# Will this change to a Trainium2 kernel pass its check?

The kernel runs 3 model parts in a row (nomic, lumina, bloom560) on the 8 cores of one Trainium2 chip. It is written with Tile and Bass and kept as a source tree under src/, which a build step joins into one file. The check builds it, runs it in the instruction-level simulator with the race detector on, and compares the outputs with a reference. The source before the change passes.

## The change

~~~diff
--- a/src/lumina/bound.py
+++ b/src/lumina/bound.py
@@ -11,15 +11,18 @@
     return [(core.t["l_gains"][:, i, :], core.ins[f"lumina_g_{n}n"].unsqueeze(0)) for i, n in enumerate("qk")]
 def stretch(core):
     t, v = core.t, core.nc.vector
-    core.stream.need(v, "l_tables", "params")
+    core.stream.need(v, "l_tables")
     flat = t["l_cs"][:, :, :, :].rearrange("p n b c -> p n (b c)")
-    bound.stretch(core, t["l_bound"]["columns"][:, 0:1], t["l_nat"][:, 0:2, :], flat[:, 0, :], flat[:, 1, :])
+    core.l_stretched = bound.stretch(core, t["l_bound"]["columns"][:, 0:1], t["l_nat"][:, 0:2, :], flat[:, 0, :], flat[:, 1, :])
+def lengths(core):
+    t, v = core.t, core.nc.vector
+    core.stream.need(v, "params")
     core.dve.by(v.tensor_mul(t["l_squares"][:, :, :], t["l_gains"][:, :, :], t["l_gains"][:, :, :])).wait(v)
     core.dve.by(v.tensor_reduce(t["l_lengths"][:, :], t["l_squares"][:, :, :], mybir.AxisListType.X, mybir.AluOpType.max)).wait(v)
-    return core.dve.by(v.tensor_scalar_mul(t["l_lengths"][:, :], t["l_lengths"][:, :], float(E)))
-def decide(core, bank, ready):
+    core.dve.by(v.tensor_scalar_mul(t["l_lengths"][:, :], t["l_lengths"][:, :], float(E)))
+def decide(core, bank):
     t = core.t["l_bound"]
-    bound.across(core, t, bank, 1, [ready])
+    bound.across(core, t, bank, 1, [core.l_stretched])
     lengths = core.t["l_lengths"]
     return bound.decide(core, t, t["tops"][:, 0:1], lengths[:, 0:1], lengths[:, 1:2])
 
--- a/src/lumina/ffn.py
+++ b/src/lumina/ffn.py
@@ -53,10 +53,10 @@
         dests.append((core.t["l_hidb"][:, m, :], lambda view: view[:, PAIR:PAIR + NEXT]))
     return units.lhsT("g", m), units.lhsT("u", m), dests
 FIRST = (4, 5, 0, 1)
-def first(core, units, ready, came, next_came):
+def first(core, units, ready, came, joined):
     t = core.t
-    parts = [(marks, [t[name][:, k, :] for k in range(KD)], columns, tiles) for marks, name, columns, tiles in (
-        (ready, "l_h2T_own", BLOCK, range(4)), ((came,), "l_h2T", BLOCK, range(4)), ((next_came,), "l_h2b", NEXT, range(2, 4)))]
+    parts = [(marks, [rhs[:, k, :] for k in range(KD)], rhs.shape[2], tiles) for marks, rhs, tiles in (
+        (ready, t["l_h2T_own"], range(4)), ((came,), t["l_h2T"], range(2)), ((joined,), t["l_H"][:, :, BLOCK:], range(2, 4)))]
     first_tiles(core, core.banks.ring(*TURNED, *OUT), [_tile(core, units, m) for m in FIRST], parts, core.l_silu)
     _spent(core, units, 2)
     _spent(core, units, 0)
--- a/src/lumina/flow.py
+++ b/src/lumina/flow.py
@@ -71,9 +71,8 @@
     b_att.loads(core)
     b_cache.projections(core, [*core.now(), y_came.left])
     l_ffn.start(core)
-    l_ffn.first(core, core.l_units, marks, came, next_came)
+    l_ffn.first(core, core.l_units, marks, came, joined)
     x2_came = l_out.share_x2(core, exchange)
-    joined.wait(pe)
     l_ffn.hidden(core, core.l_units, range(2, EARLY))
     parts_came = l_ffn.early(core, exchange, core.dve.mark())
     core.stream.quiet(parts_came)
--- a/src/lumina/fold.py
+++ b/src/lumina/fold.py
@@ -5,9 +5,9 @@
 from src.lumina.config import KD, KX
 PARTS = ((slice(0, 2), PAIR, 0), (slice(0, 2), SINGLE, 256), (slice(2, 3), slice(0, 192), 384))
 class Fold:
-    FIRST = 5
+    FIRST = 7
     def __init__(self, core):
-        self.core = core
+        self.core, self.done = core, 0
         self.ring = Ring(Slot(core.t["l_fold"][:, i, :, :]) for i in range(2))
     def between(self, m):
         core = self.core
@@ -15,9 +15,14 @@
             core.mod_ready = mod.vectors(core, self.came)
             for eng in (core.nc.scalar, core.nc.vector):
                 core.stream.need(eng, "l_wraw")
-        if 0 < m - self.FIRST <= KX:
-            self._weights(m - self.FIRST - 1)
-    def _weights(self, k):
+        elif m > self.FIRST:
+            self._weights()
+    def rest(self):
+        while self.done < KX:
+            self._weights()
+    def _weights(self):
+        k = self.done
+        self.done += 1
         core, t, v = self.core, self.core.t, self.core.nc.vector
         raw, plus = t["l_wraw"], t["l_plus"]
         tmp = self.ring.next()
--- a/src/lumina/inputs.py
+++ b/src/lumina/inputs.py
@@ -9,7 +9,7 @@
         p.halves(name, ins[f"lumina_g_{low}n"], ins[f"lumina_g_{high}n"])
 def tables(core):
     blocks = [((core.pid + s % 2) & 1) * 4 + xored(core.pid >> 1, s // 2) for s in range(8)]
-    core.stream.group("l_tables", [(core.t["l_cs"][:, n, s, :], core.ins[name][bass.ds(block * 128, 128), :])
+    core.stream.group("l_tables", [(core.t["l_cs"][16 * s:16 * (s + 1), n, :, :], core.ins[name][bass.ds(block * 128, 128), :].rearrange("(q j) c -> q j c", j=8))
                                    for s, block in enumerate(blocks) for n, name in enumerate(("lumina_cos", "lumina_sin"))])
 def modulation(core, firsts):
     view = core.ins["lumina_w_mod"].rearrange("(k p) c -> p k c", p=128)
--- a/src/lumina/prep.py
+++ b/src/lumina/prep.py
@@ -9,16 +9,18 @@
             out = t["l_nat"][:, :, 128 * n + 64 * r:128 * n + 64 * (r + 1)].rearrange("p b (c two) -> p b c two", two=2)
             mark = core.dve.by(v.tensor_copy(out, t["l_cs"][:, n, :, :].unsqueeze(3).to_broadcast([128, T // 128, 32, 2])))
     return mark
-def turn(core, ring, ready):
-    t, pe = core.t, core.nc.tensor
-    ready.wait(pe)
+def turn(core, ring):
+    t, pe, turned = core.t, core.nc.tensor, []
+    core.l_spread.wait(pe)
     for half in range(2):
         bank = ring.next()
         ps = half_words(bank.take(pe))
         moves = [(ps[:, 128 * (4 * n + i):128 * (4 * n + i + 1)], t["l_nat"][:, 4 * half + i, 128 * n:128 * (n + 1)])
                  for n in range(2) for i in range(4)]
-        done = core.pe.by(transposes(core, moves))
-        out = t["l_tabT"][:, :, 512 * half:512 * (half + 1)]
-        bank.give(core.on_act(out, ps.rearrange("p (n c) -> p n c", n=2), "Copy", (done,)))
-    return core.act.mark()
+        turned.append((bank, ps, core.pe.by(transposes(core, moves))))
+    return turned
+def keep(core, turned):
+    tab = core.t["l_tabT"][:, :, :].rearrange("p n (c j) -> p n j c", j=8)
+    for half, (bank, ps, done) in enumerate(turned):
+        bank.give(core.on_act(tab[:, :, 4 * half:4 * (half + 1), :], ps.rearrange("p (n j c) -> p n j c", n=2, j=4), "Copy", (done,)))
 
--- a/src/nomic/flow.py
+++ b/src/nomic/flow.py
@@ -32,6 +32,7 @@
 def bulk(core, came):
     core.stream.quiet(came)
     n_in.late(core)
+    l_in.tables(core)
 def small(core):
     for name in ("g_a", "b_a"):
         core.params.vector(f"n_{name}", core.ins[f"nomic_{name}"])
@@ -92,18 +93,22 @@
     small(core)
     l_in.modulation(core, (0, 4))
     att.guard(fork, [])
+    l_bound.stretch(core)
+    core.l_stretched.wait(v)
+    core.l_spread = l_prep.spread(core)
     arrived = n_att.send(core, exchange, att.run(n_att.UNITS, [valued], on_dve=range(4)))
     core.stream.quiet(arrived[-1])
     l_in.modulation(core, (8,))
-    l_in.projections(core)
     tiles = n_out.begin(core, arrived)
     core.params.turn(core.banks.slot[4])
     core.params.ready.wait(act)
     scond = l_mod.condition(core)
     core.pin_table()
     tiles = n_out.project(core, tiles, arrived)
+    turned = l_prep.turn(core, core.banks.ring(6, 7))
     marks = n_out.normalize(core, tiles)
     came = n_out.send(core, exchange, marks)
+    l_prep.keep(core, turned)
     core.l_units = l_ffn.Units(core)
     x1 = n_out.natural(core)
     fold = l_fold.Fold(core)
@@ -111,31 +116,26 @@
         columns = bank.view[:, UNIT:]
         fold.came = l_mod.share(core, exchange, bank, columns, l_mod.matvec(core, columns, scond))
         core.stream.quiet(came)
-        l_in.tables(core)
+        l_in.projections(core)
         core.stream.quiet(fold.came)
         n_in.down(core, free)
-        core.l_units.fetch([("d", 0), ("d", 1), ("g", 1)], core.now())
+        core.l_units.fetch([("d", 0), ("d", 1), ("g", 0)], core.now())
     def between(m):
         fold.between(m)
-        if m == 8:
-            core.l_bounded = l_bound.stretch(core)
-            core.l_bounded.wait(v)
-            core.l_spread = l_prep.spread(core)
-        if m == 10:
-            l_prep.turn(core, core.banks.ring(0, 1), core.l_spread)
-        if m == 11:
-            core.l_bounded = l_bound.decide(core, core.banks.slot[2], core.l_bounded)
+        if m == 5:
+            l_bound.lengths(core)
+        if m == 6:
+            core.l_bounded = l_bound.decide(core, core.banks.slot[2])
     hid = n_ffn.hidden(core, marks, came, modulate, between)
     b_cache.load_keys(core, [core.pe.mark()])
     fed = core.pe.mark()
     main_came = n_ffn.sibling(core, exchange, hid)
+    fold.rest()
     core.stream.quiet(main_came)
     core.l_units.load(2, [fed])
     core.pin_table()
     x1.wait(pe)
     y_main = n_fin.normalize(core, 0, MAIN, "main", *n_ffn.own(core, "main", main_came))
-    banks = core.banks.ring(0, 1, 2, 3)
-    turned = [b_cache.turn(core, banks, 4, True)]
     xn = l_hand.normalize(core, y_main)
     rest_came = n_ffn.share_rests(core, exchange, n_ffn.rests(core))
     l_fold.biases(core)
@@ -143,8 +143,9 @@
     near = l_hand.share_near(core, exchange, own)
     far = l_hand.share_far(core, exchange, near)
     l_fold.keep_biases(core)
-    for i, two in enumerate((5, 6, 7, 3, 2, 1, 0)):
-        turned.append(b_cache.turn(core, banks, two, i % 3 == 1))
+    banks, turned = core.banks.ring(0, 1, 2, 3), []
+    for i, two in enumerate((4, 5, 6, 7, 3, 2, 1, 0)):
+        turned.append(b_cache.turn(core, banks, two, i % 3 == 2))
         if i < 6:
             l_fold.gate_row(core, i)
         if i == 3:
--- a/src/nomic/out_proj.py
+++ b/src/nomic/out_proj.py
@@ -35,7 +35,7 @@
     moved = scales(core, mo, few, EPS, stats(core, mo, few, halves, done))
     agg = stats(core, big, MAIN, *tiles[1])
     ready = [[scaled(core, mo, few, t[f"n_xhat_{rest}"][0:few, HALF * j:HALF * (j + 1)], halves[j], moved, True) for j in range(2)]]
-    core.warm(core.banks.slot[6], 4)
+    core.warm(core.banks.slot[4], 2)
     moved, halves = scales(core, big, MAIN, EPS, agg), tiles[1][0]
     ready.append([scaled(core, big, MAIN, t[f"n_xhat_{main}"][:, HALF * j:HALF * (j + 1)], halves[j], moved, j) for j in range(2)])
     for n in range(2):
@@ -45,11 +45,12 @@
     ps = [half_words(b.take(pe))[:, 0:KD // 2 * BLOCK].rearrange("p (k c) -> p k c", c=BLOCK) for b in banks]
     for (rows, at, name), marks in zip(ROWS, ready):
         for j in range(2):
-            core.warm(core.banks.slot[6], name == "main" and j == 0)
+            core.warm(core.banks.slot[0], 2 * (name == "main" and j == 0))
             marks[j].wait(pe)
             turned = core.pe.by(transposes(core, [(ps[k % 2][:, k // 2, at:at + rows], t[f"n_xhat_{name}"][0:rows, 128 * k:128 * (k + 1)])
                                                   for k in range(KD // 2 * j, KD // 2 * (j + 1))]))
     turned.wait(v)
+    core.warm(core.banks.slot[0], 3)
     marks = []
     for k in range(KD):
         out, gain, bias = t["n_x1T"][:, 0, k, :], core.params.col("n_g_a", k), core.params.col("n_b_a", k)
~~~

## Review

The diff moves l_bound.stretch, l_prep.turn, l_in.tables and l_in.projections to other points of src/nomic/flow.py. This read is to show the order around those hunks: which banks, engines and marks stand before and after each moved statement?

~~~text
$ cat -n src/nomic/flow.py | sed -n '75,154p'
75	        if i % 2 == 0:
76	            n_qkv.value(core, vring, next(tiles))
77	        lengths.sums(1)
78	    n_qkv.value(core, vring, next(tiles))
79	    lengths.sums()
80	    longest = lengths.longest()
81	    turned = rope.flush()
82	    n_qkv.value(core, vring, next(tiles))
83	    decided = n_bound.decide(core, core.banks.slot[6], [longest])
84	    for kt in tiles:
85	        valued = n_qkv.value(core, vring, kt)
86	    turned.wait(pe)
87	    came.left.wait(v)
88	    core.padded.wait(pe)
89	    fork = Fork(core, core.t["n_bound"]["flag"][:, :], [decided])
90	    free = [*core.now(), came.left]
91	    n_in.up(core, free)
92	    small(core)
93	    l_in.modulation(core, (0, 4))
94	    att.guard(fork, [])
95	    arrived = n_att.send(core, exchange, att.run(n_att.UNITS, [valued], on_dve=range(4)))
96	    core.stream.quiet(arrived[-1])
97	    l_in.modulation(core, (8,))
98	    l_in.projections(core)
99	    tiles = n_out.begin(core, arrived)
100	    core.params.turn(core.banks.slot[4])
101	    core.params.ready.wait(act)
102	    scond = l_mod.condition(core)
103	    core.pin_table()
104	    tiles = n_out.project(core, tiles, arrived)
105	    marks = n_out.normalize(core, tiles)
106	    came = n_out.send(core, exchange, marks)
107	    core.l_units = l_ffn.Units(core)
108	    x1 = n_out.natural(core)
109	    fold = l_fold.Fold(core)
110	    def modulate(bank):
111	        columns = bank.view[:, UNIT:]
112	        fold.came = l_mod.share(core, exchange, bank, columns, l_mod.matvec(core, columns, scond))
113	        core.stream.quiet(came)
114	        l_in.tables(core)
115	        core.stream.quiet(fold.came)
116	        n_in.down(core, free)
117	        core.l_units.fetch([("d", 0), ("d", 1), ("g", 1)], core.now())
118	    def between(m):
119	        fold.between(m)
120	        if m == 8:
121	            core.l_bounded = l_bound.stretch(core)
122	            core.l_bounded.wait(v)
123	            core.l_spread = l_prep.spread(core)
124	        if m == 10:
125	            l_prep.turn(core, core.banks.ring(0, 1), core.l_spread)
126	        if m == 11:
127	            core.l_bounded = l_bound.decide(core, core.banks.slot[2], core.l_bounded)
128	    hid = n_ffn.hidden(core, marks, came, modulate, between)
129	    b_cache.load_keys(core, [core.pe.mark()])
130	    fed = core.pe.mark()
131	    main_came = n_ffn.sibling(core, exchange, hid)
132	    core.stream.quiet(main_came)
133	    core.l_units.load(2, [fed])
134	    core.pin_table()
135	    x1.wait(pe)
136	    y_main = n_fin.normalize(core, 0, MAIN, "main", *n_ffn.own(core, "main", main_came))
137	    banks = core.banks.ring(0, 1, 2, 3)
138	    turned = [b_cache.turn(core, banks, 4, True)]
139	    xn = l_hand.normalize(core, y_main)
140	    rest_came = n_ffn.share_rests(core, exchange, n_ffn.rests(core))
141	    l_fold.biases(core)
142	    own = l_hand.turn(core, (core.banks.slot[4], core.banks.slot[5]), xn)
143	    near = l_hand.share_near(core, exchange, own)
144	    far = l_hand.share_far(core, exchange, near)
145	    l_fold.keep_biases(core)
146	    for i, two in enumerate((5, 6, 7, 3, 2, 1, 0)):
147	        turned.append(b_cache.turn(core, banks, two, i % 3 == 1))
148	        if i < 6:
149	            l_fold.gate_row(core, i)
150	        if i == 3:
151	            y_rest = n_fin.normalize(core, 1, REST, "rest", *n_ffn.own_rest(core, rest_came))
152	    core.kt_ready = turned[-4:]
153	    rest_came.left.wait(v)
154	    lefts = [main_came.left, rest_came.left, *(m.left for m in arrived)]
~~~

The lines show l_in.tables moving from inside modulate (line 114) to bulk, and the stretch and spread from between(8) to before n_att.send at line 95. Where are the moved tiles l_cs, l_nat, l_bound, l_tabT, l_gains and l_wraw placed, and which lines write or read them?

~~~text
$ grep -rnE 'l_cs|l_nat|l_tabT|l_bound"|l_squares|l_lengths|l_gains|l_wraw|l_plus|l_fold"|l_h2b|l_H"|l_h2T|l_spread|Fold\(|l_stretched' src
src/nomic/flow.py:109:    fold = l_fold.Fold(core)
src/nomic/flow.py:123:            core.l_spread = l_prep.spread(core)
src/nomic/flow.py:125:            l_prep.turn(core, core.banks.ring(0, 1), core.l_spread)
src/lumina/flow.py:19:    fork = Fork(core, core.t["l_bound"]["flag"][:, :], [core.l_bounded])
src/lumina/inputs.py:12:    core.stream.group("l_tables", [(core.t["l_cs"][:, n, s, :], core.ins[name][bass.ds(block * 128, 128), :])
src/lumina/inputs.py:20:        core.stream.load("l_wraw", core.t["l_wraw"][:, i, :, :], core.ins[f"lumina_w_{n}"].rearrange("(k p) c -> p k c", p=128))
src/lumina/bound.py:6:    core.t["l_bound"] = bound.place(region, "l_bound")
src/lumina/bound.py:7:    region.take("l_gains", [1, 2, E], BF16)
src/lumina/bound.py:8:    region.take("l_squares", [1, 2, E], F32)
src/lumina/bound.py:9:    region.take("l_lengths", [1, 2], F32)
src/lumina/bound.py:11:    return [(core.t["l_gains"][:, i, :], core.ins[f"lumina_g_{n}n"].unsqueeze(0)) for i, n in enumerate("qk")]
src/lumina/bound.py:15:    flat = t["l_cs"][:, :, :, :].rearrange("p n b c -> p n (b c)")
src/lumina/bound.py:16:    bound.stretch(core, t["l_bound"]["columns"][:, 0:1], t["l_nat"][:, 0:2, :], flat[:, 0, :], flat[:, 1, :])
src/lumina/bound.py:17:    core.dve.by(v.tensor_mul(t["l_squares"][:, :, :], t["l_gains"][:, :, :], t["l_gains"][:, :, :])).wait(v)
src/lumina/bound.py:18:    core.dve.by(v.tensor_reduce(t["l_lengths"][:, :], t["l_squares"][:, :, :], mybir.AxisListType.X, mybir.AluOpType.max)).wait(v)
src/lumina/bound.py:19:    return core.dve.by(v.tensor_scalar_mul(t["l_lengths"][:, :], t["l_lengths"][:, :], float(E)))
src/lumina/bound.py:21:    t = core.t["l_bound"]
src/lumina/bound.py:23:    lengths = core.t["l_lengths"]
src/lumina/plan.py:16:    Region(core, P, P_FOLDED, (N_PREP, N_FFN)).take("l_wraw", [128, 3, KD, 64 * HEADS], BF16)
src/lumina/plan.py:19:    low.take("l_cs", [128, 2, T // 128, 32], BF16)
src/lumina/plan.py:21:    e.take("l_nat", [128, T // 128, 256], BF16, (N_PREP, N_FFN))
src/lumina/plan.py:24:    e.take("l_tabT", [128, 2, T], BF16)
src/lumina/plan.py:26:    Region(core, P_WORK, S, (N_FFN, N_FFN)).take("l_fold", [128, 2, 3, 64 * HEADS], F32)
src/lumina/plan.py:36:    o.take("l_h2T_own", [128, KD, BLOCK], BF16, (L_OUT, L_FFN))
src/lumina/plan.py:38:    e.take("l_h2b", [128, KD, NEXT], BF16)
src/lumina/plan.py:43:    e.take("l_h2b_own", [128, KD, NEXT], BF16)
src/lumina/plan.py:52:    s.take("l_plus", [128, 2, KD], F32)
src/lumina/plan.py:71:    b.take("l_h2T", [128, KD, BLOCK], BF16)
src/lumina/plan.py:72:    b.take("l_H", [128, KD, PAIR + NEXT], BF16)
src/lumina/mod.py:25:        core.dve.by(v.tensor_scalar_add(t["l_plus"][:, i, :], flat[:, KD * j:KD * (j + 1)], 1.0))
src/lumina/fold.py:11:        self.ring = Ring(Slot(core.t["l_fold"][:, i, :, :]) for i in range(2))
src/lumina/fold.py:17:                core.stream.need(eng, "l_wraw")
src/lumina/fold.py:22:        raw, plus = t["l_wraw"], t["l_plus"]
src/lumina/fold.py:34:    raw, mod0 = t["l_wraw"], t["l_modb"]
src/lumina/fold.py:35:    core.stream.need(pe, "l_wraw")
src/lumina/ffn.py:59:        (ready, "l_h2T_own", BLOCK, range(4)), ((came,), "l_h2T", BLOCK, range(4)), ((next_came,), "l_h2b", NEXT, range(2, 4)))]
src/lumina/ffn.py:68:        mark = tile(core, gate, up, [t["l_H"][:, k, 0:width] for k in range(KD)], width, core.l_silu, dests, between)
src/lumina/out_proj.py:56:            out, gain, bias = t["l_h2T_own"][:, k, :], t["l_plus"][:, 1, k:k + 1], flat[:, 3 * KD + k:3 * KD + k + 1]
src/lumina/out_proj.py:69:    came = exchange.post("l_h2T", lambda r: [(r ^ 1, t["l_h2T"][:, :, :], t["l_h2T_own"][:, :, :])], last)
src/lumina/out_proj.py:72:    narrow = core.dve.by(v.tensor_copy(t["l_h2b_own"][:, :, :], t["l_h2T_own"][:, :, 0:NEXT]))
(49 lines in all)
~~~

src/lumina/plan.py places l_cs at line 19 without phases of its own, l_nat at line 21 with phases (N_PREP, N_FFN), l_tabT at line 24, l_wraw at line 16 and l_fold at line 26; src/lumina/bound.py places l_bound and l_gains at lines 6 and 7. What addresses and phases do the regions low and e there have?

~~~text
$ cat -n src/lumina/plan.py | sed -n '1,75p'
1	from src.common.arena import Region
2	from src.common.core import BF16, F32
3	from src.common.layout import END, F1, F2, FFN_STATE, KEYS, P, P_FOLDED, P_MOD, P_TABLES, P_WORK, S, W, WO
4	from src.common.norms import Moments
5	from src.common.stages import L_ATT, L_FFN, L_FIN, L_OUT, L_QKV, N_ATT, N_FFN, N_FIN, N_OUT, N_PREP, N_QKV
6	from src.lumina import bound
7	from src.lumina.config import BLOCK, D, EARLY, FT, HEADS, KD, KX, MODS, NEXT, PAIR, T
8	def place(core, low):
9	    w = Region(core, W, W + 9 * 6144, None)
10	    for i, first in enumerate((N_FFN, N_FFN, N_FIN, N_FIN, N_FIN, N_FIN, N_FFN, L_QKV, L_QKV)):
11	        w.take(f"l_kept{i}" if i < 2 else f"l_unit{i - 2}", [128, 3072], BF16, (first, L_FFN))
12	    w = Region(core, FFN_STATE + 18432, F2, (L_FFN, L_FFN))
13	    for i in range(7, 10):
14	        w.take(f"l_unit{i}", [128, 3072], BF16)
15	    Region(core, WO, F2, (L_QKV, L_OUT)).take("l_wo", [128, KD, D], BF16)
16	    Region(core, P, P_FOLDED, (N_PREP, N_FFN)).take("l_wraw", [128, 3, KD, 64 * HEADS], BF16)
17	    Region(core, P_FOLDED, P_MOD, (N_FFN, L_QKV)).take("l_wf", [128, KX, 3 * 64 * HEADS], BF16)
18	    Region(core, P_MOD, P_TABLES, (N_PREP, N_OUT)).take("l_wmod", [128, KD, MODS * 128], BF16)
19	    low.take("l_cs", [128, 2, T // 128, 32], BF16)
20	    e = Region(core, P_TABLES, S, (N_PREP, N_ATT))
21	    e.take("l_nat", [128, T // 128, 256], BF16, (N_PREP, N_FFN))
22	    Region(core, P_TABLES, S, (N_FIN, L_ATT)).take("l_m2", [128, D], BF16)
23	    e.life = (N_QKV, L_QKV)
24	    e.take("l_tabT", [128, 2, T], BF16)
25	    low.take("l_m5", [128, D], BF16)
26	    Region(core, P_WORK, S, (N_FFN, N_FFN)).take("l_fold", [128, 2, 3, 64 * HEADS], F32)
27	    Region(core, P_WORK, S, (N_FIN, N_FIN)).take("l_xn", [128, D // 2], BF16)
28	    Region(core, P_MOD, P_WORK, (N_FIN, L_QKV)).take("l_xnT", [128, 8, KX, BLOCK], BF16)
29	    core.t["l_rope_at"] = Region(core, P_WORK, P_TABLES, (L_QKV, L_QKV))
30	    at = W + 9 * 6144, F1 + 6144, P_WORK, P_WORK + 3072, P_WORK + 9216
31	    *core.t["l_probs_at"], core.t["l_sums_at"] = [Region(core, a, a + 2048, (L_ATT, L_ATT)) for a in at]
32	    o = Region(core, P_WORK, P_WORK + 10400, (L_OUT, L_OUT))
33	    o.take("l_xn2", [128, D], BF16)
34	    o.at += 3072
35	    Region(core, o.at, S, (L_FIN, L_FIN)).take("l_gated_y", [128, 512], F32)
36	    o.take("l_h2T_own", [128, KD, BLOCK], BF16, (L_OUT, L_FFN))
37	    e = Region(core, P + 16384, P_WORK, (L_OUT, L_FIN))
38	    e.take("l_h2b", [128, KD, NEXT], BF16)
39	    e.take("l_x2b", [128, 8, NEXT], F32)
40	    e.take("l_bparts", [128, 1024], BF16)
41	    e.take("b_oparts", [128, 1024], BF16)
42	    e.take("l_x2b_own", [128, 8, NEXT], F32)
43	    e.take("l_h2b_own", [128, KD, NEXT], BF16)
44	    e.life = (L_FFN, L_FIN)
45	    e.take("l_hidb", [128, EARLY, NEXT], BF16)
46	    e.take("l_silu", [128, 2, PAIR + NEXT], BF16)
47	    core.t["spare"] = e
48	    s = Region(core, S, END, (N_PREP, L_FIN))
49	    s.take("l_scond", [128, KD], BF16)
50	    s.take("l_modc", [128, MODS], F32)
51	    s.take("l_modT", [128, 8, MODS], F32)
52	    s.take("l_plus", [128, 2, KD], F32)
53	    s.take("l_modb", [128, 8 * MODS], BF16)
54	    s.take("l_bias", [128, 2, 3], F32)
55	    s.take("l_vbias", [1, 64 * HEADS], BF16)
56	    s.take("l_ones", [1, 128], BF16)
57	    core.t["l_mo"] = [Moments(s, f"l_mo{i}", 4) for i in range(2)]
58	    core.t["small"] = s
59	    bound.place(core, s)
60	    a = Region(core, F2, P, (L_QKV, L_ATT))
61	    a.take("l_KT", [128, HEADS, T], BF16)
62	    a.take("l_QT", [128, HEADS, T], BF16)
63	    a.take("l_V", [128, T // 128, HEADS, 128], BF16)
64	    a.life = (L_ATT, L_OUT)
65	    a.take("l_mixA", [128, T], BF16)
66	    a.take("l_mixB", [64, T], BF16)
67	    Region(core, F1 + 3072, WO, (L_QKV, L_OUT)).take("l_mixT", [128, KD, BLOCK], BF16)
68	    b = Region(core, F2, P, (L_OUT, L_FIN))
69	    b.take("l_x2", [128, D], F32)
70	    b.life = (L_OUT, L_FFN)
71	    b.take("l_h2T", [128, KD, BLOCK], BF16)
72	    b.take("l_H", [128, KD, PAIR + NEXT], BF16)
73	    g = Region(core, FFN_STATE, FFN_STATE + 18432, (L_FFN, L_FIN))
74	    g.take("l_rs", [128, D], BF16)
75	    g.take("l_y", [128, D], BF16)
~~~

src/lumina/plan.py gives l_nat and l_tabT consecutive places from P_TABLES, l_nat for N_PREP to N_FFN, and puts l_kept0, l_kept1 and l_unit0 to l_unit6 at W; the region low comes as an argument, so its address is still open. The diff changes the unit fetched in nomic/flow.py to g 0 and the parts of first: what does Units in src/lumina/ffn.py hold, and in which slot and order?

~~~text
$ cat -n src/lumina/ffn.py | sed -n '1,80p'
1	from concourse import bass
2	from src.common.exchange import parts_to_all
3	from src.common.glu import copy_out, first_tiles, tile, two_halves
4	from src.common.mm import accumulate
5	from src.common.sems import Ring, Slot
6	from src.common.topology import NEAR
7	from src.lumina.config import BLOCK, EARLY, FT, KD, NEXT, PAIR
8	from src.lumina.out_proj import OUT, TURNED
9	class Units:
10	    def __init__(self, core):
11	        t = core.t
12	        self.core, self.view, self.slot = core, {}, {}
13	        ring = [Slot(t[f"l_unit{i}"]) for i in range(10)]
14	        first = [("g", 2), ("u", 2), ("g", 0), ("u", 0), ("g", 1), ("u", 1)]
15	        self.order = first + [(n, j) for j in range(3, FT // 2) for n in "gu"] + [("d", j) for j in range(2, FT // 2)]
16	        self.place = {unit: ring[i % 10] for i, unit in enumerate(self.order)} | {("d", i): Slot(t[f"l_kept{i}"]) for i in range(2)}
17	    def load(self, count, after=()):
18	        units = self.order[:count]
19	        self.fetch(units, after)
20	    def fetch(self, units, after=()):
21	        first = ((self.core.pid >> 1) & 3) * 2
22	        for name, j in units:
23	            slot = self.place[name, j]
24	            at = ((first + j) & 7) * 256
25	            if name == "d":
26	                view = slot.view[:, :].rearrange("p (k c) -> p k c", k=2)
27	                src = self.core.ins["lumina_w_down"][bass.ds(at, 256), :].rearrange("(k p) c -> p k c", p=128)
28	            else:
29	                view = slot.view[:, :].rearrange("p (k c) -> p k c", k=KD)
30	                src = self.core.ins["lumina_w_gate" if name == "g" else "lumina_w_up"].rearrange("(k p) c -> p k c", p=128)[:, :, bass.ds(at, 256)]
31	            self.core.stream.load(f"l_{name}{j}", view, src, [*slot.owed, *after])
32	            self.view[name, j], self.slot[name, j] = view, slot
33	            if (name, j) in self.order:
34	                self.order.remove((name, j))
35	    def lhsT(self, name, m):
36	        if m % 2 == 0:
37	            self.core.stream.need(self.core.nc.tensor, f"l_{name}{m // 2}")
38	        return [self.view[name, m // 2][:, k, 128 * (m % 2):128 * (m % 2 + 1)] for k in range(KD)]
39	def start(core):
40	    t = core.t
41	    core.glu_banks = core.banks.ring(4, 5, 6, 7)
42	    core.l_silu = Ring(Slot(t["l_silu"][:, i, :]) for i in range(2))
43	    core.l_gated_y = Slot(t["l_gated_y"])
44	    core.l_down, core.side = core.banks.ring(0, 1, 4, 5), core.banks.ring(2, 3)
45	def _spent(core, units, j, load=True):
46	    for name in "gu":
47	        units.slot[name, j].give(core.pe.mark())
48	    if load:
49	        units.load(2)
50	def _tile(core, units, m):
51	    dests = [(core.t["l_hidT"][:, m, :], lambda view: view[:, 0:PAIR])]
52	    if m < EARLY:
53	        dests.append((core.t["l_hidb"][:, m, :], lambda view: view[:, PAIR:PAIR + NEXT]))
54	    return units.lhsT("g", m), units.lhsT("u", m), dests
55	FIRST = (4, 5, 0, 1)
56	def first(core, units, ready, came, next_came):
57	    t = core.t
58	    parts = [(marks, [t[name][:, k, :] for k in range(KD)], columns, tiles) for marks, name, columns, tiles in (
59	        (ready, "l_h2T_own", BLOCK, range(4)), ((came,), "l_h2T", BLOCK, range(4)), ((next_came,), "l_h2b", NEXT, range(2, 4)))]
60	    first_tiles(core, core.banks.ring(*TURNED, *OUT), [_tile(core, units, m) for m in FIRST], parts, core.l_silu)
61	    _spent(core, units, 2)
62	    _spent(core, units, 0)
63	def hidden(core, units, tiles, between=lambda: None):
64	    t = core.t
65	    for m in tiles:
66	        gate, up, dests = _tile(core, units, m)
67	        width = PAIR + NEXT if m < EARLY else PAIR
68	        mark = tile(core, gate, up, [t["l_H"][:, k, 0:width] for k in range(KD)], width, core.l_silu, dests, between)
69	        if m % 2:
70	            _spent(core, units, m // 2, m >= EARLY)
71	    return mark
72	def early(core, exchange, ready):
73	    t, pe = core.t, core.nc.tensor
74	    ready.wait(pe)
75	    core.stream.need(pe, "l_d0", "l_d1")
76	    units = core.l_units.view
77	    mark = two_halves(core, core.side.next(), NEXT, [t["l_hidb"][:, m, :] for m in range(EARLY)],
78	                      lambda cols: [units["d", m // 2][:, m % 2, cols] for m in range(EARLY)], t["l_bparts"][0:NEXT, :], t["l_m5"])
79	    return exchange.post("l_bparts", parts_to_all(t["l_bparts"], NEXT), [mark])
80	PIECES = ((0, 256), (256, 256), (512, 256), (768, 256), (1024, 256), (1280, 128), (1408, 128))
~~~

src/lumina/ffn.py:14-16 put g 0 in l_unit2 and g 1 in l_unit4; src/lumina/plan.py:10-11 start l_unit2 at N_FIN and l_unit4 at N_FFN, so the new fetch writes W + 4*6144 in the nomic FFN. Which other tiles lie in W, and where do l_tables' region low, S, P_TABLES and the stages come from?

~~~text
$ grep -rnE 'Region\(core, W\b|\bW \+|\bW, |\blow\b|^(W|P|S|F1|F2|WO|END|FFN_STATE|P_[A-Z]+|KEYS|W_[A-Z]+)\b.*=|N_PREP.*=|"n_unit|take\(f"n_|units\.load|units\.fetch|glu\.|def (load|quiet|need|group)\b' src
src/schedule.py:34:    region = Region(core, LOW, W, (N_PREP, END))
src/common/params.py:16:    def halves(self, name, low, high):
src/common/params.py:18:        if low is high:
src/common/params.py:19:            self.pairs.append((row.rearrange("o (a b) -> o a b", a=2), low.unsqueeze(0).unsqueeze(0).to_broadcast([1, 2, 64])))
src/common/params.py:21:            self.pairs += [(row[:, 0:64], low.unsqueeze(0)), (row[:, 64:128], high.unsqueeze(0))]
src/common/params.py:24:    def load(self, others=()):
src/common/stages.py:1:(N_PREP, N_QKV, N_ATT, N_OUT, N_FFN, N_FIN, L_QKV, L_ATT, L_OUT, L_FFN, L_FIN, B_ATT, B_FFN, END) = range(14)
src/common/stream.py:6:    def load(self, name, out, in_, after=()):
src/common/stream.py:15:    def group(self, name, pairs):
src/common/stream.py:21:    def quiet(self, *posts):
src/common/stream.py:23:    def need(self, eng, *names):
src/common/consts.py:36:def load(core, region, epsilons, early):
src/common/layout.py:1:LOW, W, A, F1, WO, F2, P, S, END = 16512, 26624, 70400, 101248, 109568, 146432, 169728, 226304, 229368
src/common/layout.py:2:P_FOLDED = P + 13824
src/common/layout.py:3:P_MOD = P_FOLDED + 6912
src/common/layout.py:4:P_WORK = P_MOD + 12288
src/common/layout.py:5:P_TABLES = P_MOD + 27648
src/common/layout.py:6:FFN_STATE = WO
src/common/layout.py:7:KEYS = F1 - 16384
src/nomic/flow.py:117:        core.l_units.fetch([("d", 0), ("d", 1), ("g", 1)], core.now())
src/nomic/flow.py:133:    core.l_units.load(2, [fed])
src/nomic/flow.py:159:    core.l_units.load(4, [*core.kt_ready, y_rest, *lefts])
src/nomic/bound.py:7:KEYS = 64
src/nomic/bound.py:11:        self.ring = Ring(Slot(r.take(f"n_square{i}", [128, UNIT], BF16)) for i, r in enumerate(regions))
src/nomic/plan.py:3:from src.common.layout import A, F1, F2, P, P_FOLDED, P_MOD, W, WO
src/nomic/plan.py:8:    w = Region(core, W, A, (N_PREP, N_FFN))
src/nomic/ffn.py:66:    (low, high), done = own(core, "rest", came)
src/nomic/ffn.py:69:    return [low, core.t["n_rest_high"][:, :]], moved
src/build.py:158:def load(name):
src/lumina/flow.py:70:    core.l_units.load(3, [projected])
src/lumina/flow.py:80:    core.l_units.load(2)
src/lumina/inputs.py:8:    for name, low, high in (("l_gain0", "q", "q"), ("l_gain1", "k", "k"), ("l_gain2", "q", "k")):
src/lumina/inputs.py:9:        p.halves(name, ins[f"lumina_g_{low}n"], ins[f"lumina_g_{high}n"])
src/lumina/inputs.py:22:    def load(rows, k, first):
src/lumina/plan.py:3:from src.common.layout import END, F1, F2, FFN_STATE, KEYS, P, P_FOLDED, P_MOD, P_TABLES, P_WORK, S, W, WO
src/lumina/plan.py:8:def place(core, low):
src/lumina/plan.py:9:    w = Region(core, W, W + 9 * 6144, None)
src/lumina/plan.py:19:    low.take("l_cs", [128, 2, T // 128, 32], BF16)
src/lumina/plan.py:25:    low.take("l_m5", [128, D], BF16)
src/lumina/plan.py:30:    at = W + 9 * 6144, F1 + 6144, P_WORK, P_WORK + 3072, P_WORK + 9216
(44 lines in all)
~~~

The grep shows src/nomic/plan.py:8 placing a region from W for N_PREP to N_FFN, src/common/stages.py:1 numbering N_FIN after N_FFN, and src/schedule.py:34 making a region at LOW for the whole run. Which tiles does the region at src/nomic/plan.py:8 hold, at which offsets, and what covers W + 4*6144 to W + 5*6144?

~~~text
$ cat -n src/nomic/plan.py | sed -n '1,60p'
1	from src.common.arena import Region
2	from src.common.core import BF16, F32
3	from src.common.layout import A, F1, F2, P, P_FOLDED, P_MOD, W, WO
4	from src.common.norms import Moments
5	from src.common.stages import L_OUT, N_ATT, N_FFN, N_FIN, N_OUT, N_PREP, N_QKV
6	from src.nomic.config import BLOCK, D, FT, HEADS, KD, OWN, REST, T, UNIT
7	def place(core):
8	    w = Region(core, W, A, (N_PREP, N_FFN))
9	    w.take("n_wqkv", [128, 3, KD, 64 * HEADS], BF16, (N_PREP, N_QKV))
10	    w.take("n_wo", [128, KD, D], BF16, (N_PREP, N_OUT))
11	    w.take("n_wg", [128, KD, FT * 128], BF16)
12	    Region(core, P_FOLDED, P_MOD, (N_PREP, N_QKV)).take("n_wB", [128, KD, 128], BF16)
13	    s = Region(core, w.at, A, (N_QKV, N_ATT))
14	    core.t["n_att_at"] = s
15	    u = Region(core, WO, F2, (N_ATT, N_FFN))
16	    u.take("n_wu", [128, KD, FT * 128], BF16)
17	    u.take("n_wd", [128, FT, D], BF16)
18	    a = Region(core, A, F1, (N_PREP, N_FIN))
19	    a.take("n_rows", [128, 4, D], BF16)
20	    a.take("n_x_main", [128, D], BF16, (N_PREP, N_OUT))
21	    a.take("n_x_rest", [REST, D], BF16, (N_PREP, N_OUT))
22	    core.t["n_mo"] = [Moments(a, f"n_mo{i}", 2) for i in range(2)]
23	    a.take("n_mixT", [128, KD, BLOCK], BF16, (N_ATT, N_OUT))
24	    a.take("n_mixA", [128, OWN], BF16, (N_ATT, N_OUT))
25	    a.take("n_mixB", [64, OWN], BF16, (N_ATT, N_OUT))
26	    a.take("n_x1_main", [128, D], BF16, (N_OUT, N_FIN))
27	    a.take("n_x1T", [128, 2, KD, BLOCK], BF16, (N_OUT, N_FFN))
28	    a.take("n_rs_main", [128, D], BF16, (N_FFN, N_FIN))
29	    for at, name, shape, dtype, first in ((A + 6144, "n_rs_rest", [REST, D], BF16, N_FFN), (A + 7680, "n_mid_rest0", [REST, D // 2], F32, N_FIN),
30	                                          (A + 9472, "n_x1_rest", [REST, D], BF16, N_FFN), (A + 11008, "n_mid_rest1", [REST, D // 2], F32, N_FIN),
31	                                          (F1 + 6144, "n_rest_high", [REST, D // 2], F32, N_FIN)):
32	        Region(core, at, at + 1536, (first, N_FIN)).take(name, shape, dtype)
33	    e = Region(core, F1, F2 + 1024, (N_PREP, N_QKV))
34	    e.take("n_xT", [128, 2, KD, OWN], BF16)
35	    e.take("n_tabT", [128, 2, T], BF16)
36	    core.t["n_rope_at"] = Region(core, e.at, e.at + 4608, (N_QKV, N_QKV))
37	    core.t["n_squares_at"] = [Region(core, e.at + at, e.at + at + 640, (N_QKV, N_QKV)) for at in (4608, 6144)]
38	    e.take("n_x_nat", [128, 10, D + 256], BF16, (N_PREP, N_PREP))
39	    e.at += 1024 + 2560
40	    e.take("n_cs", [128, 2, 10, 32], BF16, (N_PREP, N_PREP))
41	    k = Region(core, F2 + 1024, P, (N_PREP, N_ATT))
42	    k.take("n_KT", [128, HEADS, T], BF16)
43	    k.take("n_QT", [128, HEADS, OWN], BF16)
44	    k.take("n_V", [128, T // 128, HEADS, 128], BF16)
45	    k.take("n_stretch", [128, 2, 320], BF16, (N_PREP, N_QKV))
46	    core.t["n_sums_at"] = Region(core, k.at, P, (N_QKV, N_ATT))
47	    f = Region(core, F1, WO, (N_FIN, L_OUT))
48	    f.take("n_y_main", [128, D], BF16)
49	    f.take("n_y_rest", [REST, D], BF16)
50	    f.life = (N_OUT, N_OUT)
51	    f.take("n_xhat_main", [128, D], BF16)
52	    f.take("n_xhat_rest", [REST, D], BF16)
53	    h = Region(core, F2, P, (N_FFN, N_FFN))
54	    h.take("n_silu", [128, 2, UNIT], BF16)
55	    h.take("n_hidT", [128, FT, UNIT], BF16, (N_FFN, N_FIN))
56	    h.take("n_part_main", [128, D], BF16, (N_FFN, N_FIN))
57	    h.take("n_part_rest", [2 * REST, D], BF16, (N_FFN, N_FIN))
58	    h.life = (N_FIN, N_FIN)
59	    h.take("n_mid_main", [128, D], F32)
~~~

The grep also points to src/nomic/ffn.py, whose hidden is given modulate and between at src/nomic/flow.py:128. Which weight tiles does hidden read, in what order, and at which m are modulate and between called, so that the fetch of g 0 can be placed against the last reader of those bytes?

~~~text
$ cat -n src/nomic/ffn.py | sed -n '1,62p'
1	from src.common.glu import copy_out, first_tiles, tile
2	from src.common.mm import accumulate
3	from src.common.sems import Ring, Slot
4	from src.nomic.config import BLOCK, D, FT, KD, MAIN, REST, UNIT
5	HALF = D // 2
6	FIRST = 4
7	RESTS_AT = 7
8	OWN, SIB, RESTS = slice(0, MAIN), slice(MAIN, 2 * MAIN), slice(2 * MAIN, UNIT)
9	def _tile(core, m):
10	    t, dests = core.t, []
11	    for first, n, at in ((0, MAIN, 0), (MAIN, REST, 2 * MAIN)):
12	        cols = t["n_hidT"][:, m, at:at + 2 * n].rearrange("p (i j) -> p i j", j=n)
13	        dests.append((cols, lambda view, a=first, n=n: view.rearrange("p (i j) -> p i j", j=BLOCK)[:, :, a:a + n]))
14	    cols = slice(128 * m, 128 * (m + 1))
15	    return [*([t[name][:, k, cols] for k in range(KD)] for name in ("n_wg", "n_wu")), dests]
16	def hidden(core, ready, came, waiting, between):
17	    t, pe = core.t, core.nc.tensor
18	    core.stream.need(pe, "n_wg", "n_wu")
19	    core.glu_banks = core.banks.ring(4, 5, 6, 7)
20	    silu = Ring(Slot(t["n_silu"][:, i, :]) for i in range(2))
21	    parts = [(marks, [t["n_x1T"][:, s, k, :] for k in range(KD)], BLOCK, range(FIRST)) for s, marks in enumerate((ready, (came,)))]
22	    mark = first_tiles(core, core.banks.ring(4, 5, 6, 7, 0, 1, 2, 3), [_tile(core, m) for m in range(FIRST)], parts, silu, lambda: waiting(core.banks.slot[3]))
23	    rhs = [t["n_x1T"][:, :, k, :] for k in range(KD)]
24	    for m in range(FIRST, FT):
25	        mark = tile(core, *_tile(core, m)[:2], rhs, UNIT, silu, _tile(core, m)[2])
26	        between(m)
27	    return mark
28	def _down(core, which, rows, first, close, halves=range(2)):
29	    t, pe, out = core.t, core.nc.tensor, []
30	    for j in halves:
31	        cols = slice(HALF * j, HALF * (j + 1))
32	        ps = core.banks.slot[first + j].take(pe)[0:rows, 0:HALF]
33	        accumulate(core, ps, [(t["n_hidT"][:, k, which], t["n_wd"][:, k, cols]) for k in range(FT)], stop=close)
34	        out.append((ps, core.pe.by(core.last_matmul)))
35	    return out
36	def sibling(core, exchange, ready):
37	    t, marks = core.t, []
38	    core.stream.need(core.nc.tensor, "n_wd")
39	    ready.wait(core.nc.tensor)
40	    for j, (ps, done) in enumerate(_down(core, SIB, MAIN, 0, True)):
41	        marks.append(copy_out(core, j, t["n_part_main"][:, HALF * j:HALF * (j + 1)], ps, done))
42	        core.banks.slot[j].give(marks[-1])
43	    return exchange.post("n_rs_main", lambda r: [(r ^ 1, t["n_rs_main"][:, :], t["n_part_main"][:, :])], marks)
44	def rests(core):
45	    t, pe, ps = core.t, core.nc.tensor, core.banks.slot[RESTS_AT].take(core.nc.tensor)
46	    halves = [ps[64 * j:64 * j + 2 * REST, 0:HALF] for j in range(2)]
47	    for k in range(FT):
48	        for j, half in enumerate(halves):
49	            inst = pe.matmul(half, lhsT=t["n_hidT"][:, k, RESTS], rhs=t["n_wd"][:, k, HALF * j:HALF * (j + 1)], start=k == 0, stop=k == FT - 1)
50	    done = core.pe.by(inst)
51	    core.n_rests = [half[0:REST, :] for half in halves]
52	    return [core.on_act(t["n_part_rest"][REST:2 * REST, HALF * j:HALF * (j + 1)], half[REST:2 * REST, :], "Copy", (done,)) for j, half in enumerate(halves)]
53	def share_rests(core, exchange, marks):
54	    t = core.t
55	    return exchange.post("n_rs_rest", lambda r: [(r ^ 1, t["n_rs_rest"][:, :], t["n_part_rest"][REST:2 * REST, :])], marks)
56	def own(core, name, came):
57	    t, pe, rows = core.t, core.nc.tensor, MAIN if name == "main" else REST
58	    halves = [ps for ps, _ in _down(core, OWN, MAIN, 2, False)] if name == "main" else core.n_rests
59	    came.wait(pe)
60	    for j, ps in enumerate(halves):
61	        cols, ident = slice(HALF * j, HALF * (j + 1)), core.c["ident"][0:rows, 0:rows]
62	        pairs = [(ident, t[f"n_x1_{name}"][0:rows, cols]), (ident, t[f"n_rs_{name}"][0:rows, cols])]
~~~

src/nomic/plan.py:8-11 puts n_wqkv, n_wo and n_wg one after the other from W, and src/nomic/ffn.py:15-26 reads n_wg for each m from FIRST to FT after waiting ran at line 22. Hazards: g 0 over n_wg, banks 0, 4, 6 and 7, l_nat before attention, the moved joined wait. What are KD, D, HEADS and FT, and what does take add per tile?

~~~text
$ grep -rnE '\b(KD|D|FT|HEADS|F|KX|PAIR|NEXT|BLOCK|MAIN|REST|EARLY|UNIT)\b[A-Z0-9a-z_, ]*= |def now|def take|self\.at \+?=|self\.at = |def mark\(|def by\(|joined = |joined=|return \[.*mark\(\)|OUT, |TURNED' src
src/bloom/config.py:1:B, D, FF, E, PAST = 16, 1024, 4096, 64, 512
src/bloom/config.py:2:KD = D // 128
src/bloom/config.py:3:FT = FF // 8 // 128
src/bloom/plan.py:4:from src.common.stages import B_ATT, B_FFN, END, L_ATT, L_FFN, L_OUT, L_QKV, N_FIN, N_PREP
src/bloom/plan.py:12:    a.take("b_wu", [128, KD, 128 * FT], BF16, (L_OUT, END))
src/common/stages.py:1:(N_PREP, N_QKV, N_ATT, N_OUT, N_FFN, N_FIN, L_QKV, L_ATT, L_OUT, L_FFN, L_FIN, B_ATT, B_FFN, END) = range(14)
src/common/arena.py:21:    def take(self, name, shape, dtype, life=None):
src/common/arena.py:23:        self.at += -(-prod(shape[1:]) * mybir.dt.size(dtype) // 32) * 32
src/common/core.py:28:    def now(self):
src/common/core.py:29:        return [c.mark() for c in (self.pe, self.act, self.dve)]
src/common/sems.py:11:    def by(self, inst, step=1):
src/common/sems.py:15:    def mark(self):
src/common/sems.py:25:    def take(self, *engs):
src/common/heads.py:1:PAIR, SINGLE = slice(0, 128), slice(128, 192)
src/nomic/config.py:1:T, D, FF, E = 1280, 768, 3072, 64
src/nomic/config.py:2:KD = D // 128
src/nomic/config.py:3:HEADS = 3
src/nomic/config.py:4:MAIN, REST = 128, 32
src/nomic/config.py:5:BLOCK = MAIN + REST
src/nomic/config.py:7:UNIT = 2 * BLOCK
src/nomic/config.py:8:FT = FF // 2 // 128
src/nomic/bound.py:12:        self.at = {"q": 0, "k": KEYS}
src/nomic/bound.py:21:        if self.at == {"q": 0, "k": KEYS}:
src/nomic/plan.py:5:from src.common.stages import L_OUT, N_ATT, N_FFN, N_FIN, N_OUT, N_PREP, N_QKV
src/nomic/plan.py:26:    a.take("n_x1_main", [128, D], BF16, (N_OUT, N_FIN))
src/nomic/plan.py:27:    a.take("n_x1T", [128, 2, KD, BLOCK], BF16, (N_OUT, N_FFN))
src/nomic/plan.py:50:    f.life = (N_OUT, N_OUT)
src/lumina/config.py:1:T, D, FF, E = 1024, 1536, 4096, 64
src/lumina/config.py:2:KD, KX = D // 128, D // 256
src/lumina/config.py:3:HEADS = 3
src/lumina/config.py:4:BLOCK, PAIR = 128, 256
src/lumina/config.py:5:NEXT, EARLY = 16, 4
src/lumina/config.py:6:UNIT = 512
src/lumina/config.py:7:FT = FF // 2 // 128
src/lumina/flow.py:67:    joined = l_out.join(core, came, next_came)
src/lumina/plan.py:5:from src.common.stages import L_ATT, L_FFN, L_FIN, L_OUT, L_QKV, N_ATT, N_FFN, N_FIN, N_OUT, N_PREP, N_QKV
src/lumina/plan.py:32:    o = Region(core, P_WORK, P_WORK + 10400, (L_OUT, L_OUT))
src/lumina/plan.py:36:    o.take("l_h2T_own", [128, KD, BLOCK], BF16, (L_OUT, L_FFN))
src/lumina/plan.py:37:    e = Region(core, P + 16384, P_WORK, (L_OUT, L_FIN))
src/lumina/plan.py:68:    b = Region(core, F2, P, (L_OUT, L_FIN))
(46 lines in all)
~~~

src/nomic/config.py and src/lumina/config.py give nomic KD 6, D 768, HEADS 3, FT 12 and lumina KD 12: n_wg spans W+16128 to W+34560, l_unit2 W+24576 to W+30720. core.now takes marks of pe, act and dve. In src/common/stream.py, what do load, group, quiet and need wait for, and can anything hold the g 0 transfer behind hidden?

~~~text
$ cat -n src/common/stream.py | sed -n '1,40p'
1	from src.common.sems import Count
2	class Stream:
3	    def __init__(self, tc, eng, name, ring, landed):
4	        self.tc, self.eng, self.issued, self.landed = tc, eng, 0, landed
5	        self.counts = [Count(tc, f"{name}{i}") for i in range(ring)]
6	    def load(self, name, out, in_, after=()):
7	        count = self.counts[self.issued % len(self.counts)]
8	        self.issued += 1
9	        count.wait(self.eng, count.n)
10	        for m in after:
11	            m.wait(self.eng)
12	        mark = count.by(self.eng.dma_start(out=out, in_=in_), 16)
13	        self.landed.setdefault(name, []).append(mark)
14	        return mark
15	    def group(self, name, pairs):
16	        count = Count(self.tc, name)
17	        self.landed[name] = [[count.by(self.eng.dma_start(out=out, in_=in_), 16) for out, in_ in pairs][-1]]
18	    def hold(self, *marks):
19	        for m in marks:
20	            m.wait(self.eng)
21	    def quiet(self, *posts):
22	        self.hold(*posts, *(p.left for p in posts))
23	    def need(self, eng, *names):
24	        for name in names:
25	            for m in self.landed[name]:
26	                m.wait(eng)
~~~

src/common/stream.py:6-14 makes a load wait its ring count and the marks in after, so g 0 waits for now() and what stands ahead on its engine, not for hidden's later tiles. The bank hazard is still open: in src/nomic/out_proj.py, which banks do begin, project and normalize take around l_prep.turn's ring(6, 7), whose give comes after send?

~~~text
$ cat -n src/nomic/out_proj.py | sed -n '1,80p'
1	from src.common.banks import half_words
2	from src.common.mm import accumulate, transposes
3	from src.common.norms import scaled, scales, stats
4	from src.nomic.config import BLOCK, D, EPS, KD, MAIN, REST
5	HALF = D // 2
6	ROWS = ((REST, MAIN, "rest"), (MAIN, 0, "main"))
7	def _add(core, tiles, ks, **kw):
8	    t, marks = core.t, []
9	    for rows, at, cols, _, ps in tiles:
10	        accumulate(core, ps, [(t["n_mixT"][:, k, at:at + rows], t["n_wo"][:, k, cols]) for k in ks], start=False, **kw)
11	        marks.append(core.pe.by(core.last_matmul))
12	    return marks
13	def begin(core, arrived):
14	    t, pe, c = core.t, core.nc.tensor, core.c
15	    core.stream.need(pe, "n_wo", "n_x_own")
16	    tiles = []
17	    for n, (rows, at, name) in enumerate(ROWS):
18	        for j in range(2):
19	            tiles.append((rows, at, slice(HALF * j, HALF * (j + 1)), name, core.banks.slot[2 * n + j].take(pe)[0:rows, 0:HALF]))
20	    for rows, at, cols, name, ps in tiles:
21	        accumulate(core, ps, [(c["ident"][0:rows, 0:rows], t[f"n_x_{name}"][0:rows, cols])], stop=False)
22	    for m in arrived[:2]:
23	        m.wait(pe)
24	    _add(core, tiles, range(4), stop=False)
25	    return tiles
26	def project(core, tiles, arrived):
27	    for m in arrived[2:]:
28	        m.wait(core.nc.tensor)
29	    marks = _add(core, tiles, (4, 5))
30	    return [([tiles[2 * n][4], tiles[2 * n + 1][4]], marks[2 * n:2 * n + 2]) for n in range(2)]
31	def normalize(core, tiles):
32	    t, v, pe = core.t, core.nc.vector, core.nc.tensor
33	    (few, _, rest), (_, _, main) = ROWS
34	    (mo, big), (halves, done) = t["n_mo"], tiles[0]
35	    moved = scales(core, mo, few, EPS, stats(core, mo, few, halves, done))
36	    agg = stats(core, big, MAIN, *tiles[1])
37	    ready = [[scaled(core, mo, few, t[f"n_xhat_{rest}"][0:few, HALF * j:HALF * (j + 1)], halves[j], moved, True) for j in range(2)]]
38	    core.warm(core.banks.slot[6], 4)
39	    moved, halves = scales(core, big, MAIN, EPS, agg), tiles[1][0]
40	    ready.append([scaled(core, big, MAIN, t[f"n_xhat_{main}"][:, HALF * j:HALF * (j + 1)], halves[j], moved, j) for j in range(2)])
41	    for n in range(2):
42	        for j in range(2):
43	            core.banks.slot[2 * n + j].give(ready[n][j])
44	    banks = core.banks.slot[4], core.banks.slot[5]
45	    ps = [half_words(b.take(pe))[:, 0:KD // 2 * BLOCK].rearrange("p (k c) -> p k c", c=BLOCK) for b in banks]
46	    for (rows, at, name), marks in zip(ROWS, ready):
47	        for j in range(2):
48	            core.warm(core.banks.slot[6], name == "main" and j == 0)
49	            marks[j].wait(pe)
50	            turned = core.pe.by(transposes(core, [(ps[k % 2][:, k // 2, at:at + rows], t[f"n_xhat_{name}"][0:rows, 128 * k:128 * (k + 1)])
51	                                                  for k in range(KD // 2 * j, KD // 2 * (j + 1))]))
52	    turned.wait(v)
53	    marks = []
54	    for k in range(KD):
55	        out, gain, bias = t["n_x1T"][:, 0, k, :], core.params.col("n_g_a", k), core.params.col("n_b_a", k)
56	        if k % 2:
57	            marks.append(core.on_act(out, ps[1][:, k // 2, :], "Identity", (turned,), scale=gain, bias=bias))
58	        else:
59	            marks.append(core.dve.by(v.tensor_scalar(out, ps[0][:, k // 2, :], gain, bias, core.alu.mult, core.alu.add)))
60	        banks[k % 2].give(marks[-1])
61	    return marks
62	def natural(core):
63	    t, v = core.t, core.nc.vector
64	    core.stream.need(v, "n_rows")
65	    for rows, at, name in ROWS:
66	        hat, x1 = t[f"n_xhat_{name}"], t[f"n_x1_{name}"]
67	        core.dve.by(v.tensor_mul(x1[0:rows, :], hat[0:rows, :], t["n_rows"][0:rows, 0, :])).wait(v)
68	        mark = core.dve.by(v.tensor_add(x1[0:rows, :], x1[0:rows, :], t["n_rows"][0:rows, 1, :]))
69	    return mark
70	def send(core, exchange, marks):
71	    t = core.t
72	    return exchange.post("n_x1T", lambda r: [(r ^ 1, t["n_x1T"][:, 1, :, :], t["n_x1T"][:, 0, :, :])], marks[-2:])
~~~

src/nomic/out_proj.py takes slots 0 to 3 at line 19 and 4 and 5 at line 45, gives 0 to 3 at line 43, and names slot 6 only for warm, which the diff moves to 4 and 0. What warm itself takes these lines did not show. In src/common/glu.py, at what point does first_tiles call waiting, and which marks does PE await per part?

~~~text
$ cat -n src/common/glu.py | sed -n '1,75p'
1	from src.common.mm import accumulate
2	def tile(core, gate, up, rhs, width, silu, dests, between=lambda: None):
3	    pe = core.nc.tensor
4	    banks, done = [core.glu_banks.next(), core.glu_banks.next()], []
5	    for bank, weights in zip(banks, (gate, up)):
6	        ps = bank.take(pe)[:, 0:width]
7	        shaped = ps if len(rhs[0].shape) == 2 else ps.rearrange("p (a b) -> p a b", b=rhs[0].shape[-1])
8	        pairs = list(zip(weights, rhs))
9	        half = len(pairs) // 2
10	        accumulate(core, shaped, pairs[:half], stop=False)
11	        between()
12	        done.append(core.pe.by(accumulate(core, shaped, pairs[half:], start=False)))
13	        between()
14	    return _activate(core, banks, done, width, silu, dests)
15	def _activate(core, banks, done, width, silu, dests):
16	    v, s = core.nc.vector, silu.next()
17	    s.take(core.nc.scalar)
18	    act = core.on_act(s.view[:, 0:width], banks[0].view[:, 0:width], "Silu", (done[0],))
19	    banks[0].give(act)
20	    done[1].wait(v)
21	    act.wait(v)
22	    for out, pick in dests:
23	        mark = core.dve.by(v.tensor_mul(out, pick(s.view[:, 0:width]), pick(banks[1].view[:, 0:width])))
24	    banks[1].give(mark)
25	    s.give(mark)
26	    return mark
27	def first_tiles(core, banks, tiles, parts, silu, between=lambda: None):
28	    pe, at = core.nc.tensor, [0] * len(tiles)
29	    slots = [[banks.next(), banks.next()] for _ in tiles]
30	    for n, (marks, rhs, width, which) in enumerate(parts):
31	        if n == 1:
32	            between()
33	        early = marks if len(marks) == len(rhs) else ()
34	        for m in marks[len(early):]:
35	            m.wait(pe)
36	        for i in which:
37	            done = []
38	            for lhsT, bank in zip(tiles[i], slots[i]):
39	                ps = bank.take(pe)[:, at[i]:at[i] + width]
40	                for k, operands in enumerate(zip(lhsT, rhs)):
41	                    if early:
42	                        early[k].wait(pe)
43	                    inst = accumulate(core, ps, [operands], start=k == 0, stop=k == len(rhs) - 1)
44	                done.append(core.pe.by(inst))
45	            at[i] += width
46	            if not any(i in later for *_, later in parts[n + 1:]):
47	                mark = _activate(core, slots[i], done, at[i], silu, tiles[i][2])
48	    return mark
49	def two_halves(core, bank, rows, lhsT, weights, out, gate=None):
50	    pe, v = core.nc.tensor, core.nc.vector
51	    ps = bank.take(pe)
52	    halves = [(ps[32 * j:32 * j + rows, :], weights(slice(512 * j, 512 * (j + 1)))) for j in range(2)]
53	    for k, a in enumerate(lhsT):
54	        for half, w in halves:
55	            accumulate(core, half, [(a, w[k])], start=k == 0, stop=k == len(lhsT) - 1)
56	    core.pe.by(core.last_matmul).wait(v)
57	    for j, (half, _) in enumerate(halves):
58	        cols = slice(512 * j, 512 * (j + 1))
59	        if gate is None:
60	            mark = core.dve.by(v.tensor_copy(out[:, cols], half))
61	        else:
62	            mark = core.dve.by(v.tensor_mul(out[:, cols], half, gate[32 * j:32 * j + rows, cols]))
63	    bank.give(mark)
64	    return mark
65	def copy_out(core, on_act, out, ps, done):
66	    if on_act:
67	        return core.on_act(out, ps, "Copy", (done,))
68	    done.wait(core.nc.vector)
69	    return core.dve.by(core.nc.vector.tensor_copy(out, ps))
~~~

src/common/glu.py:30-33 calls the waiting lambda at part 1, before that part's matmuls; line 44 marks PE per bank, so a PE mark taken by that lambda covers none of that part's matmuls. PE then waits for came and the banks, not for g 0. Still open from the diff's out_proj hunk: in src/common/core.py, past now() at line 28, what does warm take, write and give?

~~~text
$ cat -n src/common/core.py | sed -n '1,75p'
1	from concourse import mybir
2	from src.common.arena import Arena
3	from src.common.banks import Banks
4	from src.common.sems import Count
5	from src.common.stream import Stream
6	F32, BF16 = mybir.dt.float32, mybir.dt.bfloat16
7	class Core:
8	    def __init__(self, tc, ins):
9	        nc = self.nc = tc.nc
10	        Count.every.clear()
11	        self.tc, self.ins = tc, {name: tensor[:] for name, tensor in ins.items()}
12	        self.pe, self.act, self.dve = Count(tc, "pe"), Count(tc, "act"), Count(tc, "dve")
13	        self.arena = Arena(nc)
14	        self.banks = Banks(nc)
15	        self.pool = Count(tc, "pool")
16	        landed = {}
17	        self.stream, self.front = Stream(tc, nc.sync, "stream", 12, landed), Stream(tc, nc.scalar, "front", 12, landed)
18	        self.t, self.dram, self.counts, self.alu = {}, {}, {}, mybir.AluOpType
19	        self.gated = {}
20	        self.stored = {}
21	    def place(self, name, shape, dtype, offset, life):
22	        self.t[name] = self.arena.place(name, shape, dtype, offset, life)
23	        return self.t[name]
24	    def count(self, name):
25	        if name not in self.counts:
26	            self.counts[name] = Count(self.tc, name)
27	        return self.counts[name]
28	    def now(self):
29	        return [c.mark() for c in (self.pe, self.act, self.dve)]
30	    def mark_all(self, *engs):
31	        for m in self.now():
32	            for eng in engs:
33	                m.wait(eng)
34	    def warm(self, bank, n, columns=512):
35	        ps = bank.take(self.nc.tensor)
36	        self.zeros_ready.wait(self.nc.tensor)
37	        for _ in range(n):
38	            self.nc.tensor.matmul(ps[:, 0:columns], lhsT=self.t["zeros"][:, 0:128], rhs=self.t["zeros"][:, 0:columns], start=True, stop=True)
39	    def pin_table(self):
40	        self.nc.scalar.preload_act_table_set("natural_log_exp_and_others")
41	    def on_pool(self, inst):
42	        return self.pool.by(inst)
43	    def on_act(self, out, in_, func="Copy", after=(), **kw):
44	        for m in after:
45	            m.wait(self.nc.scalar)
46	        return self.act.by(self.nc.scalar.activation(out, in_, getattr(mybir.ActivationFunctionType, func), **kw))
~~~

src/common/core.py:34-38 shows warm taking its bank, writing zeros by PE and giving nothing; slot 0 is given at src/nomic/out_proj.py:43 before the new slot 0 warms, and slot 4 is taken again by PE at line 45. The g 0 fetch has no such wait and lands on n_wg, which hidden is still reading. Does the check report that overlap, and under which name?

## Verdict

1. The change fetches g 0 instead of g 1 in modulate. src/lumina/ffn.py:14-16 puts g 0 in l_unit2 and g 1 in l_unit4.
2. src/lumina/plan.py:9-11: l_unit2 is W+4*6144 = W+24576 to W+30720, first stage N_FIN; l_unit4 starts at W+6*6144 = W+36864, first stage N_FFN.
3. src/nomic/plan.py:8-11 with KD 6, D 768, HEADS 3, FT 12: n_wqkv 3*6*192*2 = 6912, n_wo 6*768*2 = 9216, n_wg 6*1536*2 = 18432 bytes. n_wg is W+16128 to W+34560. The old g 1 lay beyond it; g 0 lies inside it.
4. modulate runs before part 1 (src/common/glu.py:30-33). PE then reads n_wg for part 1 and m 4 to 11 (src/nomic/ffn.py:15-26). The bytes at 8448 to 14592 within n_wg include all of k = 3 (9216 to 12288), so each m reads them.
5. The load waits for its ring count and now(), marks taken before those reads (src/common/stream.py:6-14, src/common/core.py:28-29). Those PE reads do not wait for g 0. The mark fed, taken after hidden, is passed to the later load of g 2 and u 2, not to the fetch of g 0. This likely fires.
6. Warm banks: slots 0 to 3 are given at src/nomic/out_proj.py:43 before the new slot 0 warms; slot 4 has PE as its next taker. l_nat and l_tabT have consecutive places from P_TABLES; l_nat begins at N_PREP.
7. Open, weighed as smaller: the body of bound.stretch and across, the column order in join, the code of bank take and give.

Forecast: data race.

## The check

~~~text
tile_stack_nomic_lumina_bloom560.py: 54 modules, 2516 lines
E   concourse.bass_interp.WorkerRaceCondition: Worker process crashed during simulation: 1 (exit code 1), 2 (exit code 1), 3 (exit code 1), 4 (exit code 1), 7 (exit code 1)
E   Worker 1 raised bass_rust.RaceCondition: Single-core race (core 0)
E   WRITE(timed_kernel/l_unit2_143) without proper synchronization with prior op READ(timed_kernel/n_wg_98) which is PE instruction #594, but this WRITE is only synchronized with PE instructions through #590. The current op is SDMA packets on HWDGE queue of SP (qSPDynamicHW) engines 0,1,2,3,4,5,6,7,8,9,10,11,12,13,14,15 (#74 on engine 0).
E   Prior Instruction I-1668 :  PE Matmult out=[dt.float32@psum_all_set+2208:[[4096, 128], [1, 160]]] in=[dt.bfloat16@timed_kernel/n_x1T_115_set+1440:[[1920, 128], [1, 160]], dt.bfloat16@timed_kernel/n_wg_98_set+4608:[[9216, 128], [1, 128]]] start_tensor_calc=False stop_tensor_calc=False tile_size=(128, 128) tile_position=(0, 0)  layer=timed_kernel
E   Current Instruction I-1663 :  SP DMACopy out=[dt.bfloat16@timed_kernel/l_unit2_143_set:[[3072, 128], [256, 12], [1, 256]], R64[SP_bcreg0_lo:SP_bcreg0_hi]] in=[dt.bfloat16@lumina_w_gate_set:R[SP_tmp_39583][[2048, 128], [262144, 12], [1, 256]], R64[SP_bcreg0_lo:SP_bcreg0_hi]] queue=qSPDynamicHW mode=Copy oob_is_err=True cce_op=AluOpType.bypass single_packet=False ant_dge_precooked=True  update:S[stream3]+=16 layer=timed_kernel
E   Prior READ AP: PhysicalAccessPattern(ap=[[9216, 128], [1, 128]], offset=4608, dtype=dt.bfloat16, dynamic_ap_info=None, memref='timed_kernel/n_wg_98', memsetref='timed_kernel/n_wg_98_set', shape_register=None, bass_ap=None)
E   Current WRITE AP: PhysicalAccessPattern(ap=[[3072, 128], [256, 12], [1, 256]], offset=0, dtype=dt.bfloat16, dynamic_ap_info=None, memref='timed_kernel/l_unit2_143', memsetref='timed_kernel/l_unit2_143_set', shape_register=None, bass_ap=None)
E   Shadow view of prior READ:768
E   Shadow view of current WRITE:1292
E   Prior Instruction Traceback:
E     File "test_sim_stack_nomic_lumina_bloom560.py", line 1161, in test_tile_stack_nomic_lumina_bloom560
E       _rtest()
E     File "test_sim_stack_nomic_lumina_bloom560.py", line 867, in test_tile_stack_nomic_lumina_bloom560
E       _ret = tile_stack_nomic_lumina_bloom560_kernel(tc, ins, outs)
E     File "src/main.py:8, in tile_stack_nomic_lumina_bloom560_kernel
E       schedule__run(tc, ins, outs)
E     File "src/schedule.py:45, in schedule__run
E       lumina_flow__layer(core, exchange, *nomic_flow__layer(core, exchange))
E     File "src/nomic/flow.py:129, in nomic_flow__layer
E       hid = nomic_ffn__hidden(core, marks, came, modulate, between)
E     File "src/nomic/ffn.py:22, in nomic_ffn__hidden
E       mark = common_glu__first_tiles(core, core.banks.ring(4, 5, 6, 7, 0, 1, 2, 3), [nomic_ffn___tile(core, m) for m in range(nomic_ffn__FIRST)], parts, silu, lambda: waiting(core.banks.slot[3]))
E     File "src/common/glu.py:43, in common_glu__first_tiles
E       inst = common_mm__accumulate(core, ps, [operands], start=k == 0, stop=k == len(rhs) - 1)
E     File "src/common/mm.py:4, in common_mm__accumulate
E       inst = core.nc.tensor.matmul(out, lhsT=lhsT, rhs=rhs, start=start and i == 0, stop=stop and i == last, **kw)
E   Current Instruction Traceback:
E     File "test_sim_stack_nomic_lumina_bloom560.py", line 1161, in test_tile_stack_nomic_lumina_bloom560
E       _rtest()
E     File "test_sim_stack_nomic_lumina_bloom560.py", line 867, in test_tile_stack_nomic_lumina_bloom560
E       _ret = tile_stack_nomic_lumina_bloom560_kernel(tc, ins, outs)
E     File "src/main.py:8, in tile_stack_nomic_lumina_bloom560_kernel
E       schedule__run(tc, ins, outs)
E     File "src/schedule.py:45, in schedule__run
E       lumina_flow__layer(core, exchange, *nomic_flow__layer(core, exchange))
E     File "src/nomic/flow.py:129, in nomic_flow__layer
E       hid = nomic_ffn__hidden(core, marks, came, modulate, between)
E     File "src/nomic/ffn.py:22, in nomic_ffn__hidden
E       mark = common_glu__first_tiles(core, core.banks.ring(4, 5, 6, 7, 0, 1, 2, 3), [nomic_ffn___tile(core, m) for m in range(nomic_ffn__FIRST)], parts, silu, lambda: waiting(core.banks.slot[3]))
E     File "src/common/glu.py:32, in common_glu__first_tiles
...
E     File "src/common/stream.py:12, in load
E       mark = count.by(self.eng.dma_start(out=out, in_=in_), 16)
E   caused by RuntimeError: in instruction I-1663: OpDebugInfo(OpDebugInfoData { op_name: None, tensorizer_id: None, filename: Some("tile_stack_nomic_lumina_bloom560.py"), lineno: Some(162), bass_funcname: Some("common_stream__Stream.load"), kernel_name: Some("test_tile_stack_nomic_lumina_bloom560:timed_kernel"), 
E   (The other workers' errors are in this exception's `raised`, and on stderr.)
1 failed
~~~

## Finding the cause

The check reported the overlap as a RaceCondition: the write of l_unit2 against a PE read of n_wg, instruction 594, while the write waits for PE only through 590. This patch fetches g 1 again, whose place l_unit4 starts at W+36864, beyond the end of n_wg at W+34560. Does the rest of the change then pass the check?

The message names a write of l_unit2 by an SP DMA, not synchronized with PE instruction 594, a read of n_wg at element 4608 (3*1536, so k = 3, m = 0). The changed fetch line in src/nomic/flow.py loads g 0 instead of g 1. src/lumina/ffn.py:14-16 gives g 0 the place l_unit2, W+24576 to W+30720 (src/lumina/plan.py:9-11, first stage N_FIN). n_wg is W+16128 to W+34560 (src/nomic/plan.py:8-11), and byte 9216 of it is W+25344, inside l_unit2. modulate runs before part 1 of first_tiles (src/common/glu.py:31-32), so core.now() takes its PE mark before part 1, the write is reported as synchronized with PE only through 590, and the part 1 read at line 43 comes after it without any order against the DMA.

~~~diff
--- a/src/nomic/flow.py
+++ b/src/nomic/flow.py
@@ -119,7 +119,7 @@
         l_in.projections(core)
         core.stream.quiet(fold.came)
         n_in.down(core, free)
-        core.l_units.fetch([("d", 0), ("d", 1), ("g", 0)], core.now())
+        core.l_units.fetch([("d", 0), ("d", 1), ("g", 1)], core.now())
     def between(m):
         fold.between(m)
         if m == 5:
~~~

The check likely passes. The early fetch then writes l_unit4, outside n_wg, and g 0 stays in the list of units for the load after the N_FFN stage, as before the change. The moved stretch, turn and joined parts likely hold, although bound.stretch and join were not read.

~~~text
tile_stack_nomic_lumina_bloom560.py: 54 modules, 2516 lines
Relative error of output 0 in the simulator: 4.432e-03
Relative error of output 1 in the simulator: 5.051e-03
Relative error of output 2 in the simulator: 6.664e-03
1 passed
~~~

## Why

In src/nomic/flow.py the change made modulate fetch g 0 instead of g 1. By src/lumina/ffn.py and src/lumina/plan.py g 0 lies in l_unit2, W+24576 to W+30720, inside n_wg, W+16128 to W+34560. The load waited for core.now(), whose PE mark preceded part 1 of first_tiles. The check reported a RaceCondition: the write of l_unit2 was synchronized with PE only through instruction 590, while instruction 594 read n_wg. Restoring g 1, in l_unit4 from W+36864, was the patch's sole edit, and the check passed with the rest of the change in place.

In these runs, a fetch in modulate given core.now() from before hidden's remaining n_wg reads held with d 0, d 1 and g 1, all placed outside n_wg, and raced when g 0, inside it, replaced g 1.

Read before the verdict: src/nomic/flow.py:75-154, src/lumina/plan.py:1-75, src/lumina/ffn.py:1-80, src/nomic/plan.py:1-60, src/nomic/ffn.py:1-62, src/common/stream.py:1-40, src/nomic/out_proj.py:1-80, src/common/glu.py:1-75, src/common/core.py:1-75.
